# Will this change to a Trainium2 kernel pass its check?

The kernel runs 3 model parts in a row (lintf, moonenc, read2) on the 8 cores of one Trainium2 chip. It is written with Tile and Bass and kept as a source tree under src/, which a build step joins into one file. The check builds it, runs it in the instruction-level simulator with the race detector on, and compares the outputs with a reference. The source before the change passes.

## The change

~~~diff
--- a/src/lintf/front.py
+++ b/src/lintf/front.py
@@ -74,7 +74,7 @@
         attend.turn(e, 1)
         attend.mix(e, 2)
         attend.turn(e, 2)
-        warm.fill(e, 7, 10, last=True)
+        warm.fill(e, 7, 5, last=True)
     return n
 def run(e, loads, n):
     with exchange.meet(e, [e.sb("mix_r")]) as cc:
--- a/src/lintf/mlp.py
+++ b/src/lintf/mlp.py
@@ -44,7 +44,7 @@
             up(e)
             down(e)
             warm.claim(e, done, 4)
-            warm.fill(e, 4, 8, last=True)
+            warm.fill(e, 4, 2, last=True)
         for k in (0, 1):
             exchange.scatter(cc, sb(f"yr{k}")[:], sb(f"yT{k}")[:], "R p S c t -> S p R c t", slot=k)
     return n
--- a/src/lintf/project.py
+++ b/src/lintf/project.py
@@ -71,7 +71,7 @@
             table.claim(e, done, *units, banks=[4, 5, 6, 7])
             table.flips(e, *units, banks=[4, 5, 6, 7])
             warm.claim(e, done, 0, 4)
-            warm.fill(e, 0, 16, last=True)
+            warm.fill(e, 0, 3, last=True)
         for k in (0, 1):
             exchange.gather(cc, sb(f"h2T_a{k}")[:], sb("h2T")[:, k], "R p c t -> S p R c t", slot=k)
     return last
--- a/src/moonenc/handover.py
+++ b/src/moonenc/handover.py
@@ -1,9 +1,9 @@
 from concourse import mybir
-from src.common import evac, exchange, warm
+from src.common import evac, exchange
 from src.lintf import fold
 from src.moonenc import layer, norm
 from src.read2 import table
-def run(e, units):
+def run(e, mid, units):
     s, sb = e.sem, e.sb
     done = {
         (s("f_ln"), 7): [sb("m_st")[:], sb("m_mv")[:], sb("m_n")[:], sb("m_ga")[:], e.pairs[1][:], sb("m_hT")[:]],
@@ -14,14 +14,13 @@
     with exchange.meet(e, [sb("m_hT_all")], stream="features") as cc:
         with e.tc.tile_critical(name="handover", done=done):
             fold.half(e, 0)
-            warm.claim(e, done, 6)
-            warm.fill(e, 6, 10)
+            table.claim(e, done, *mid, banks=[6, 7], act_only=True)
+            table.flips_on_act(e, mid[0], 0, mid[1], banks=[6, 7])
             e.dve.wait_ge(s("f_y"), 1)
             norm.to_features(e, sb("y0")[:, 0:416], sb("m_hT")[:].rearrange("p t c -> p c t"), sb("m_ga")[:, 0, :], 2, s("f_ln"), 0)
             fold.half(e, 1)
             evac.table(e, mybir.ActivationFunctionType.Exp).then_inc(s("f_spare"), 1)
             table.claim(e, done, *units, banks=[4, 5])
             table.flips(e, *units, banks=[4, 5])
-            warm.fill(e, 6, 12, last=True)
         layer.gather_features(cc, e)
 
--- a/src/moonenc/layer.py
+++ b/src/moonenc/layer.py
@@ -48,7 +48,7 @@
             if units[1]:
                 table.claim(e, done, *units, banks=[0, 1])
                 table.flips(e, *units, banks=[0, 1])
-            warm.fill(e, 2, 8, last=True)
+            warm.fill(e, 2, 2, last=True)
         exchange.scatter(cc, sb("m_mix_r")[:], sb("m_mixT")[:], "R p (S t) -> S p R t", block=True)
     return n
 def block(e, layer, x_name, loads, n, mid, units):
@@ -74,7 +74,7 @@
             n = stream.feed(e, done, loads, n)
             mlp.project(e, x[:, 0:416])
             table.claim(e, done, *mid, banks=[6, 7], act_only=True)
-            table.flips_on_act(e, mid[0], 0, mid[1], banks=[6, 7])
+            table.flips_on_act(e, mid[0], 0, 3, banks=[6, 7])
             norm.to_features(e, sb("m_x")[:], sb("m_h2T")[:104], sb("m_gm")[:, layer, :], 1, s("b_ln"), 1)
             mlp.carry(e, layer)
             warm.claim(e, done, 2)
@@ -82,14 +82,15 @@
             mlp.up(e)
             mlp.down(e, out[:])
             if not last:
-                warm.fill(e, 2, 10)
+                table.flips_on_act(e, mid[0], 3, mid[1] - 3, banks=[6, 7])
             if not last:
                 norm.to_features(e, sb("m_x")[:], sb("m_hT")[:].rearrange("p t c -> p c t"), sb("m_ga")[:, layer + 1, :], 1, s("b_ln"), 8)
             evac.table(e, ACTF.Exp).then_inc(s("b_spare"), 1)
             if units[1]:
+                e.pe.wait_ge(s("u_ev"), mid[1])
                 table.claim(e, done, *units, banks=[6, 7])
                 table.flips(e, *units, banks=[6, 7])
-            warm.fill(e, 2, 14 if last else 16, last=True)
+            warm.fill(e, 2, 2, last=True)
         if last:
             for k, (lo, width) in enumerate(((0, 416), (416, 160))):
                 exchange.gather(cc, got[:, lo : lo + width], out[0:16, 0:width], "R a f -> S (R a) f", slot=k)
--- a/src/read2/gate.py
+++ b/src/read2/gate.py
@@ -55,5 +55,5 @@
         scales(e)
         warm.fill(e, 4, 4)
         hidden(e)
-        warm.fill(e, 4, 14, last=True)
+        warm.fill(e, 4, 10, last=True)
 
--- a/src/read2/readout.py
+++ b/src/read2/readout.py
@@ -108,5 +108,5 @@
             add(e, g)
         e.pe.wait_ge(s("s_pT"), n)
         warm.claim(e, done, 4)
-        warm.fill(e, 4, 44, last=True)
+        warm.fill(e, 4, 30, last=True)
 
--- a/src/schedule.py
+++ b/src/schedule.py
@@ -22,10 +22,10 @@
         consts.table(e)
         n = project.run(e, [*lintf.late(ins), *moonenc.small(ins), *table[2:4]], n, (0, 5))
         n = mlp.run(e, [*moonenc.up(ins, 0), *moonenc.bias(ins), *moonenc.qkv(ins, 0), *table[4:7]], n)
-        handover.run(e, (5, 7))
+        handover.run(e, (5, 2), (7, 5))
         consts.moon(e)
         n = layer.attention(e, [*moonenc.out(ins, 0), *moonenc.down(ins, 0), *table[7:9]], n, (12, 2))
-        n = layer.block(e, 0, "y0", [*moonenc.qkv(ins, 1), *moonenc.out(ins, 1), *read2.gains(ins), *table[9:12]], n, (14, 3), (17, 5))
+        n = layer.block(e, 0, "y0", [*moonenc.qkv(ins, 1), *moonenc.out(ins, 1), *read2.gains(ins), *table[9:12]], n, (14, 5), (19, 3))
         n = layer.attention(e, [*moonenc.up(ins, 1), *moonenc.down(ins, 1)], n, (22, 2))
         ready.settle(e, e.sp)
         n = layer.block(e, 1, "m_x", [*read2.gate(ins), *read2.down(ins)], n, (24, 3), (27, 3))
~~~

## Review

The diff moves table flips onto act in handover.py and layer.py, splits one call of flips_on_act in two, and shortens warm.fill counts. What do claim, flips and flips_on_act in src/read2/table.py wait on and increment, and which banks and units do they index?

~~~text
$ cat -n src/read2/table.py | sed -n '1,80p'
1	from src.common import pipe
2	from src.common.arena import BF
3	UNITS = 30
4	def _unit(e, q, bank):
5	    g, u = divmod(q, 5)
6	    if u < 4:
7	        k, c = 2 * g + u // 2, 2 * (u % 2)
8	        ps = e.bank(bank, [128, 2, 512], BF)
9	        blocks = [(ps[:, n, 128 * b : 128 * b + 128], e.sb(f"tab{k}")[:, b, 128 * (c + n) : 128 * (c + n) + 128]) for n in (0, 1) for b in range(4)]
10	        return blocks, [(e.sb(f"tabT{k}")[:, c : c + 2, :], ps)]
11	    ps = e.bank(bank, [64, 2, 512], BF)
12	    blocks = [(ps[:, n, 128 * b : 128 * b + 128], e.sb(f"tab{2 * g + n}")[:, b, 512:576]) for n in (0, 1) for b in range(4)]
13	    return blocks, [(e.sb(f"tabT{2 * g + n}")[0:64, 4, :], ps[:, n, :]) for n in (0, 1)]
14	def claim(e, done, first, count, banks, act_only=False):
15	    s = e.sem
16	    pieces = sorted({2 * (q // 5) + n for q in range(first, first + count) for n in ((q % 5) // 2,) * (q % 5 < 4) + (0, 1) * (q % 5 == 4)})
17	    kept = [*(e.pairs[p][:] for p in sorted({k // 2 for k in banks})), *(e.sb(f"tabT{k}")[:] for k in pieces)]
18	    if act_only:
19	        done[(s("u_ps"), count)] = [e.sb("ident")[:], *(e.sb(f"tab{k}")[:] for k in pieces)]
20	        done[(s("u_ev"), count)] = kept
21	    else:
22	        done[(s("t_ps"), count)] = [e.sb("ident")[:], *(e.sb(f"tab{k}")[:] for k in pieces)]
23	        for b in (0, 1):
24	            done[(s(f"t_ev{b}"), (count + 1 - b) // 2)] = kept
25	def flips(e, first, count, banks):
26	    s, ring = e.sem, len(banks)
27	    for k in range(count):
28	        blocks, moves = _unit(e, first + k, banks[k % ring])
29	        if k >= ring:
30	            e.pe.wait_ge(s(f"t_ev{k % 2}"), (k - ring) // 2 + 1)
31	        pipe.transposes(e.pe, blocks, e.sb("ident")[:]).then_inc(s("t_ps"), 1)
32	        eng = e.act if k % 2 else e.dve
33	        eng.wait_ge(s("t_ps"), k + 1)
34	        for out, src in moves:
35	            last = eng.copy(out, src) if k % 2 else eng.tensor_copy(out, src)
36	        last.then_inc(s(f"t_ev{k % 2}"), 1)
37	def flips_on_act(e, first, start, count, banks):
38	    s, ring = e.sem, len(banks)
39	    for k in range(start, start + count):
40	        blocks, moves = _unit(e, first + k, banks[k % ring])
41	        if k >= ring:
42	            e.pe.wait_ge(s("u_ev"), k - ring + 1)
43	        pipe.transposes(e.pe, blocks, e.sb("ident")[:]).then_inc(s("u_ps"), 1)
44	        e.act.wait_ge(s("u_ps"), k + 1)
45	        for out, src in moves:
46	            last = e.act.copy(out, src)
47	        last.then_inc(s("u_ev"), 1)
~~~

table.py answers it: claim takes the bank pairs; flips waits on t_ev0 or t_ev1 once k reaches the ring; flips_on_act waits on u_ev. What stands around the calls in src/moonenc/layer.py, and which banks and semaphores do the neighbours there take?

~~~text
$ cat -n src/moonenc/layer.py | sed -n '1,80p'
1	from concourse import mybir
2	from src.common import evac, exchange, stream, warm
3	from src.moonenc import attend, config as C, mlp, norm, qkv
4	from src.read2 import table
5	ACTF = mybir.ActivationFunctionType
6	def attention(e, loads, n, units):
7	    s, sb, tiles = e.sem, e.sb, C.TILES
8	    done = {
9	        (s("a_qkv"), 2): [sb("m_hT_all")[:], sb("mw_qkv")[:]],
10	        (s("a_rot"), 4): [sb("m_rot")[:], sb("m_cos")[:], sb("m_sin")[:]],
11	        (s("a_qk_tp"), 2): [sb("m_qk")[:]],
12	        (s("a_qkT0"), 1): [], (s("a_qkT1"), 1): [], (s("a_s"), 2 * tiles): [],
13	        (s("a_max"), 3 * tiles): [e.pairs[0][:], sb("m_max")[:]],
14	        (s("a_sT"), tiles): [sb("m_qkT")[:], sb("m_negm")[:]],
15	        (s("a_p"), tiles): [e.pairs[1][:], e.pairs[2][:]],
16	        (s("a_mix"), tiles): [sb("m_vaug")[:], *(sb(f"m_pT{k}")[:] for k in range(3))],
17	        (s("a_mixn"), 4): [sb("m_inv")[:]],
18	        (s("a_mix_tp"), 2): [sb("m_mixn")[:]],
19	        (s("a_cp"), 2): [],
20	        (s("a_mixT0"), 1): [sb("m_mixT")[:], e.pairs[3][:]], (s("a_mixT1"), 1): [sb("m_mixT")[:], e.pairs[3][:]],
21	        (s("a_spare"), 1): [sb("spare")[:], sb("power")[:]],
22	    }
23	    with exchange.meet(e, [sb("m_mix_r")]) as cc:
24	        with e.tc.tile_critical(name="moon_attend", done=done):
25	            e.sp.wait_ge(s("a_qkv"), 2)
26	            n = stream.feed(e, done, loads, n)
27	            for b in (0, 1):
28	                qkv.project(e, b)
29	                qkv.rotate(e, b)
30	            warm.claim(e, done, 2)
31	            qkv.flip(e, 0)
32	            qkv.flip(e, 1)
33	            attend.rowmax(e, 0)
34	            for j in range(tiles):
35	                if j + 1 < tiles:
36	                    attend.rowmax(e, j + 1)
37	                attend.weights(e, j)
38	                if j == 5:
39	                    attend.divide(e, 0)
40	                if j > 0:
41	                    attend.mix(e, j - 1)
42	            attend.turn(e, 0)
43	            attend.mix(e, 5)
44	            attend.divide(e, 1)
45	            warm.fill(e, 2, 3)
46	            attend.turn(e, 1)
47	            evac.table(e, ACTF.Gelu_apprx_tanh).then_inc(s("a_spare"), 1)
48	            if units[1]:
49	                table.claim(e, done, *units, banks=[0, 1])
50	                table.flips(e, *units, banks=[0, 1])
51	            warm.fill(e, 2, 8, last=True)
52	        exchange.scatter(cc, sb("m_mix_r")[:], sb("m_mixT")[:], "R p (S t) -> S p R t", block=True)
53	    return n
54	def block(e, layer, x_name, loads, n, mid, units):
55	    s, sb, x, last = e.sem, e.sb, e.sb(x_name), layer == C.LAYERS - 1
56	    out = sb("m_y") if last else sb("m_x")
57	    got = sb("r_x") if last else sb("m_hT_all")
58	    chain = 8 if last else 15
59	    done = {
60	        (s("b_o"), 1): [sb("m_mix_r")[:], sb("mw_o")[:]],
61	        (s("b_ln"), chain): [x[:], sb("m_st")[:], sb("m_mv")[:], sb("m_n")[:], sb("m_gm")[:], e.pairs[0][:]],
62	        (s("b_xb"), 1): [sb("m_bdown")[:]],
63	        (s("b_up"), 3): [sb("mw_up")[:], sb("m_h2T")[:]],
64	        (s("b_hid"), 3): [e.pairs[1][:], e.pairs[2][:]],
65	        (s("b_dn"), 1): [sb("m_hid")[:], sb("mw_down")[:]],
66	        (s("b_y"), 1): [sb("m_xb")[:], sb("m_x")[:], out[:], e.pairs[2][:]],
67	    }
68	    done[(s("b_spare"), 1)] = [sb("spare")[:], sb("power")[:]]
69	    if not last:
70	        done[(s("b_ln"), chain)] += [sb("m_x")[:], sb("m_ga")[:], sb("m_hT")[:]]
71	    with exchange.meet(e, [got], sems=2) as cc:
72	        with e.tc.tile_critical(name="moon_block", done=done):
73	            e.sp.wait_ge(s("b_o"), 1)
74	            n = stream.feed(e, done, loads, n)
75	            mlp.project(e, x[:, 0:416])
76	            table.claim(e, done, *mid, banks=[6, 7], act_only=True)
77	            table.flips_on_act(e, mid[0], 0, mid[1], banks=[6, 7])
78	            norm.to_features(e, sb("m_x")[:], sb("m_h2T")[:104], sb("m_gm")[:, layer, :], 1, s("b_ln"), 1)
79	            mlp.carry(e, layer)
80	            warm.claim(e, done, 2)
~~~

The lines of table.py gave the waits. What does src/moonenc/handover.py hold before the change: which pairs does done list, and what precedes and follows the two fills on bank 6?

~~~text
$ cat -n src/moonenc/handover.py | sed -n '1,30p'
1	from concourse import mybir
2	from src.common import evac, exchange, warm
3	from src.lintf import fold
4	from src.moonenc import layer, norm
5	from src.read2 import table
6	def run(e, units):
7	    s, sb = e.sem, e.sb
8	    done = {
9	        (s("f_ln"), 7): [sb("m_st")[:], sb("m_mv")[:], sb("m_n")[:], sb("m_ga")[:], e.pairs[1][:], sb("m_hT")[:]],
10	        (s("f_ps"), 2): [sb("yr0")[:], sb("yr1")[:]],
11	        (s("f_y"), 2): [sb("y0")[:], sb("xb")[:], e.pairs[0][:]],
12	        (s("f_spare"), 1): [sb("spare")[:], sb("power")[:]],
13	    }
14	    with exchange.meet(e, [sb("m_hT_all")], stream="features") as cc:
15	        with e.tc.tile_critical(name="handover", done=done):
16	            fold.half(e, 0)
17	            warm.claim(e, done, 6)
18	            warm.fill(e, 6, 10)
19	            e.dve.wait_ge(s("f_y"), 1)
20	            norm.to_features(e, sb("y0")[:, 0:416], sb("m_hT")[:].rearrange("p t c -> p c t"), sb("m_ga")[:, 0, :], 2, s("f_ln"), 0)
21	            fold.half(e, 1)
22	            evac.table(e, mybir.ActivationFunctionType.Exp).then_inc(s("f_spare"), 1)
23	            table.claim(e, done, *units, banks=[4, 5])
24	            table.flips(e, *units, banks=[4, 5])
25	            warm.fill(e, 6, 12, last=True)
26	        layer.gather_features(cc, e)
~~~

handover.py showed that done lists pairs 0 and 1 and that both bank-6 fills sit after warm.claim; layer.py stopped at line 80 just before the tail. What do lines 80 to 110 of layer.py hold around the second flips and the fills?

~~~text
$ cat -n src/moonenc/layer.py | sed -n '80,115p'
80	            warm.claim(e, done, 2)
81	            warm.fill(e, 2, 4)
82	            mlp.up(e)
83	            mlp.down(e, out[:])
84	            if not last:
85	                warm.fill(e, 2, 10)
86	            if not last:
87	                norm.to_features(e, sb("m_x")[:], sb("m_hT")[:].rearrange("p t c -> p c t"), sb("m_ga")[:, layer + 1, :], 1, s("b_ln"), 8)
88	            evac.table(e, ACTF.Exp).then_inc(s("b_spare"), 1)
89	            if units[1]:
90	                table.claim(e, done, *units, banks=[6, 7])
91	                table.flips(e, *units, banks=[6, 7])
92	            warm.fill(e, 2, 14 if last else 16, last=True)
93	        if last:
94	            for k, (lo, width) in enumerate(((0, 416), (416, 160))):
95	                exchange.gather(cc, got[:, lo : lo + width], out[0:16, 0:width], "R a f -> S (R a) f", slot=k)
96	        else:
97	            gather_features(cc, e)
98	    return n
99	def gather_features(cc, e):
100	    exchange.gather(cc, e.sb("m_hT_all")[:].rearrange("p (r t) c -> p r t c", r=8), e.sb("m_hT")[:], "R p t c -> S p R t c")
~~~

The layer.py lines read so far also left semaphore counts open. Where are the names u_ps, u_ev, t_ps, t_ev and f_spare declared, cleared or waited on across src, so that counts carried from one critical block to the next can be checked?

~~~text
$ grep -rnE 'u_ps|u_ev|t_ps|t_ev|f_spare|flips_on_act|def sem|sem_clear|\.clear\(' src
src/common/env.py:14:    def sem(self, name):
src/common/sems.py:7:    "pe5": "in_mix_tp a_mix_tp u_ps",
src/common/sems.py:17:    "act4": "in_sums a_cp u_ev",
src/common/sems.py:18:    "act3": "o_spare f_spare a_spare b_spare",
src/moonenc/handover.py:12:        (s("f_spare"), 1): [sb("spare")[:], sb("power")[:]],
src/moonenc/handover.py:22:            evac.table(e, mybir.ActivationFunctionType.Exp).then_inc(s("f_spare"), 1)
src/moonenc/layer.py:77:            table.flips_on_act(e, mid[0], 0, mid[1], banks=[6, 7])
src/read2/table.py:19:        done[(s("u_ps"), count)] = [e.sb("ident")[:], *(e.sb(f"tab{k}")[:] for k in pieces)]
src/read2/table.py:20:        done[(s("u_ev"), count)] = kept
src/read2/table.py:22:        done[(s("t_ps"), count)] = [e.sb("ident")[:], *(e.sb(f"tab{k}")[:] for k in pieces)]
src/read2/table.py:24:            done[(s(f"t_ev{b}"), (count + 1 - b) // 2)] = kept
src/read2/table.py:30:            e.pe.wait_ge(s(f"t_ev{k % 2}"), (k - ring) // 2 + 1)
src/read2/table.py:31:        pipe.transposes(e.pe, blocks, e.sb("ident")[:]).then_inc(s("t_ps"), 1)
src/read2/table.py:33:        eng.wait_ge(s("t_ps"), k + 1)
src/read2/table.py:36:        last.then_inc(s(f"t_ev{k % 2}"), 1)
src/read2/table.py:37:def flips_on_act(e, first, start, count, banks):
src/read2/table.py:42:            e.pe.wait_ge(s("u_ev"), k - ring + 1)
src/read2/table.py:43:        pipe.transposes(e.pe, blocks, e.sb("ident")[:]).then_inc(s("u_ps"), 1)
src/read2/table.py:44:        e.act.wait_ge(s("u_ps"), k + 1)
src/read2/table.py:47:        last.then_inc(s("u_ev"), 1)
~~~

The listing showed that src/common/sems.py maps several names to one physical semaphore: pe5 for u_ps and act4 for u_ev. The position of the fills in handover.py and layer.py is known, but not what a fill writes. In src/common/warm.py, what does fill write, which semaphore does it increment, and what does claim add to done?

~~~text
$ cat -n src/common/warm.py | sed -n '1,30p'
1	def fill(e, bank, n, last=False):
2	    mask = e.sb("mask3")[:].rearrange("p b t -> p (b t)")
3	    for _ in range(n):
4	        product = e.pe.matmul(e.bank(bank, [128, 384]), e.sb("ident")[:], mask, start=True, stop=True)
5	    if last:
6	        product.then_inc(e.sem("warm"), 1)
7	def claim(e, done, *banks):
8	    done[(e.sem("warm"), 1)] = [e.sb("ident")[:], e.sb("mask3")[:], *(e.pairs[p][:] for p in sorted({k // 2 for k in banks}))]
~~~

warm.py increments warm once. The handover lines show fold.half ahead of the new act flips. What do the two halves in src/lintf/fold.py put on each engine, and which banks and semaphores do they take?

~~~text
$ cat -n src/lintf/fold.py | sed -n '1,60p'
1	from concourse import mybir
2	from src.common import pipe
3	ALU = mybir.AluOpType
4	def half(e, k):
5	    ps, yr = e.bank(k, [96, 512]), e.sb(f"yr{k}")
6	    for c in range(4):
7	        last = pipe.accumulate(e.pe, ps[:, 128 * c : 128 * c + 128], [(yr[:, r, c, :], e.sb("ident")[:]) for r in range(8)])
8	    last.then_inc(e.sem("f_ps"), 1)
9	    e.dve.wait_ge(e.sem("f_ps"), k + 1)
10	    cols = slice(512 * k, 512 * k + 512)
11	    e.dve.tensor_tensor(e.sb("y0")[:, cols], ps, e.sb("xb")[:, cols], ALU.add).then_inc(e.sem("f_y"), 1)
~~~

fold.half uses banks 0 and 1 and f_y. In layer.py the moved flips stand between mlp.down and norm.to_features, whose bodies are not printed. What does src/moonenc/mlp.py put on the tensor and scalar engines in project, carry, up and down, and in which banks?

~~~text
$ cat -n src/moonenc/mlp.py | sed -n '1,70p'
1	from concourse import mybir
2	from src.common import pipe
3	from src.moonenc import config as C
4	ALU, ACTF = mybir.AluOpType, mybir.ActivationFunctionType
5	def project(e, x):
6	    ps = e.bank(0, [96, 416])
7	    pipe.accumulate(e.pe, ps, [(e.sb("m_mix_r")[:, r, :], e.sb("mw_o")[:, r, :]) for r in range(8)]).then_inc(e.sem("b_o"), 1)
8	    e.dve.wait_ge(e.sem("b_o"), 1)
9	    e.dve.tensor_tensor(e.sb("m_x")[:], ps, x, ALU.add).then_inc(e.sem("b_ln"), 1)
10	    e.dve.wait_ge(e.sem("b_ln"), 1)
11	def carry(e, layer):
12	    e.pool.wait_ge(e.sem("b_ln"), 8)
13	    e.pool.tensor_tensor(e.sb("m_xb")[:], e.sb("m_x")[:], e.sb("m_bdown")[:, layer, :], ALU.add).then_inc(e.sem("b_xb"), 1)
14	def up(e):
15	    w, h = e.sb("mw_up"), e.sb("m_h2T")
16	    e.pe.wait_ge(e.sem("b_ln"), 8)
17	    for k, (lo, hi) in enumerate(((0, 5), (5, 10), (10, 13))):
18	        ps = e.bank(2 + k, [128, hi - lo, 96])
19	        for m in range(lo, hi):
20	            last = pipe.accumulate(e.pe, ps[:, m - lo, :], [(w[: 104 + (c == 3), c, m::13], h[: 104 + (c == 3), c, :]) for c in range(C.KC)])
21	        last.then_inc(e.sem("b_up"), 1)
22	        e.act.wait_ge(e.sem("b_up"), k + 1)
23	        e.act.activation(e.sb("m_hid")[:, lo:hi, :], ps, ACTF.Gelu_apprx_tanh).then_inc(e.sem("b_hid"), 1)
24	def down(e, out):
25	    ps, hid, w = e.bank(5, [96, 416]), e.sb("m_hid"), e.sb("mw_down")
26	    for m in range(C.MC):
27	        if m % 5 == 0:
28	            e.pe.wait_ge(e.sem("b_hid"), m // 5 + 1)
29	        last = e.pe.matmul(ps, hid[:, m, :], w[:, m, :], start=m == 0, stop=m == C.MC - 1)
30	    last.then_inc(e.sem("b_dn"), 1)
31	    e.dve.wait_ge(e.sem("b_dn"), 1)
32	    e.dve.wait_ge(e.sem("b_xb"), 1)
33	    e.dve.tensor_tensor(out, ps, e.sb("m_xb")[:], ALU.add).then_inc(e.sem("b_y"), 1)
34	    e.dve.wait_ge(e.sem("b_y"), 1)
~~~

mlp uses banks 0 and 2 to 5. The call of norm.to_features in handover.py and the one at layer.py line 87 follow the moved flips. What waits and banks does src/moonenc/norm.py use, and does it put instructions on the scalar engine that could wait behind the flips?

~~~text
$ cat -n src/moonenc/norm.py | sed -n '1,60p'
1	from concourse import mybir
2	from src.common import norms, pipe
3	from src.common.arena import BF
4	from src.moonenc import config as C
5	ALU = mybir.AluOpType
6	def to_features(e, x, out, gain, bank, sem, n):
7	    v, mv, rows = e.dve, e.sb("m_mv")[:], e.sb("m_n")
8	    norms.moments(v, x, e.sb("m_st")[:], mv, sem, n)
9	    e.pool.wait_ge(sem, n + 2)
10	    norms.rstd(e.pool, mv, C.EPS, e.sb("power")[:], sem, n + 2)
11	    v.wait_ge(sem, n + 4)
12	    norms.normalize(v, rows[:], x, mv).then_inc(sem, 1)
13	    ps = e.bank(bank, [104, 4, 96], BF)
14	    e.pe.wait_ge(sem, n + 5)
15	    pipe.transposes(e.pe, [(ps[:, c, :], rows[:, c::4]) for c in range(C.KC)], e.sb("ident")[:]).then_inc(sem, 1)
16	    v.wait_ge(sem, n + 6)
17	    v.tensor_tensor(out, ps, gain.unsqueeze(2).to_broadcast([104, 4, 96]), ALU.mult).then_inc(sem, 1)
~~~

norm stays off the scalar engine. Is pair 3, with bank 7, truly finished at its listed value in src/lintf/mlp.py before the handover flips?

~~~text
$ cat -n src/lintf/mlp.py | sed -n '1,50p'
1	from concourse import mybir
2	from src.common import exchange, pipe, stream, warm
3	from src.lintf import config as C
4	ACTF = mybir.ActivationFunctionType
5	def up(e):
6	    pe, w = e.pe, e.sb("w_mup")
7	    for u in range(8):
8	        n, m = divmod(u, 4)
9	        ps, hT = e.bank(4 + u % 4, [128, 8, 48]), e.sb(f"h2T_a{n}")
10	        if u > 3:
11	            pe.wait_ge(e.sem("m_gelu"), u - 3)
12	        pipe.accumulate(pe, ps, [(w[:, c, m::4], hT[:, :, c, :]) for c in range(C.KC)]).then_inc(e.sem("m_up"), 1)
13	        e.act.wait_ge(e.sem("m_up"), u + 1)
14	        out = e.sb("hidT")[:, m, C.HALF * n : C.HALF * n + C.HALF].rearrange("p (r t) -> p r t", r=8)
15	        e.act.activation(out, ps, ACTF.Gelu_apprx_tanh, bias=e.sb("vec2")[:, C.BUP + m : C.BUP + m + 1]).then_inc(e.sem("m_gelu"), 1)
16	def down(e):
17	    pe, hid, w = e.pe, e.sb("hidT"), e.sb("w_mdown")
18	    for d in range(16):
19	        c, n = divmod(d, 2)
20	        ps = e.bank(d % 4, [128, 384])
21	        pe.wait_ge(e.sem("m_gelu"), 4 * n + 4)
22	        if c > 1:
23	            pe.wait_ge(e.sem(f"m_y{n}"), c - 1)
24	        half = slice(C.HALF * n, C.HALF * n + C.HALF)
25	        pipe.accumulate(pe, ps, [(w[:, m, 128 * c : 128 * c + 128], hid[:, m, half]) for m in range(C.MC)]).then_inc(e.sem("m_dn"), 1)
26	        out, src = e.sb(f"yT{c // 4}")[:, :, c % 4, 48 * n : 48 * n + 48], ps.rearrange("p (s t) -> p s t", s=8)
27	        eng = e.act if n else e.dve
28	        eng.wait_ge(e.sem("m_dn"), d + 1)
29	        (eng.copy(out, src) if n else eng.tensor_copy(out, src)).then_inc(e.sem(f"m_y{n}"), 1)
30	def run(e, loads, n):
31	    s, sb = e.sem, e.sb
32	    done = {
33	        (s("m_up"), 4): [sb("h2T_a0")[:]],
34	        (s("m_up"), 8): [sb("h2T_a1")[:], sb("w_mup")[:]],
35	        (s("m_gelu"), 8): [sb("vec2")[:], e.pairs[2][:], e.pairs[3][:]],
36	        (s("m_y0"), 4): [sb("yT0")[:]], (s("m_y1"), 4): [sb("yT0")[:]],
37	        (s("m_dn"), 16): [sb("hidT")[:], sb("w_mdown")[:]],
38	        (s("m_y0"), 8): [sb("yT1")[:], e.pairs[0][:], e.pairs[1][:]], (s("m_y1"), 8): [sb("yT1")[:], e.pairs[0][:], e.pairs[1][:]],
39	    }
40	    with exchange.meet(e, [sb("yr0"), sb("yr1")], sems=2) as cc:
41	        with e.tc.tile_critical(name="lintf_mlp", done=done):
42	            e.sp.wait_ge(s("m_up"), 1)
43	            n = stream.feed(e, done, loads, n)
44	            up(e)
45	            down(e)
46	            warm.claim(e, done, 4)
47	            warm.fill(e, 4, 8, last=True)
48	        for k in (0, 1):
49	            exchange.scatter(cc, sb(f"yr{k}")[:], sb(f"yT{k}")[:], "R p S c t -> S p R c t", slot=k)
50	    return n
~~~

In src/lintf/mlp.py the last fill ends the critical section, and two exchange.scatter calls follow it. pe5 and act4 are shared, so the section after the handover matters. Which lines increment and await a_mix_tp, a_cp, in_mix_tp and in_sums, and on which engines?

~~~text
$ grep -rnE 'a_mix_tp|a_cp|in_mix_tp|in_sums|_mix_tp|_cp"' src
src/common/sems.py:7:    "pe5": "in_mix_tp a_mix_tp u_ps",
src/common/sems.py:17:    "act4": "in_sums a_cp u_ev",
src/moonenc/layer.py:18:        (s("a_mix_tp"), 2): [sb("m_mixn")[:]],
src/moonenc/layer.py:19:        (s("a_cp"), 2): [],
src/moonenc/attend.py:49:    pipe.transposes(e.pe, [(flat[:, t - lo, :], rows[:, t, :]) for t in range(lo, hi)], e.sb("ident")[:]).then_inc(e.sem("a_mix_tp"), 1)
src/moonenc/attend.py:51:    eng.wait_ge(e.sem("a_mix_tp"), b + 1)
src/moonenc/qkv.py:28:    e.act.copy(e.sb("m_vaug")[:, tiles, 0 : C.E], ps[:, :, 2, :]).then_inc(e.sem("a_cp"), 1)
src/moonenc/qkv.py:32:    e.pe.wait_ge(e.sem("a_cp"), b + 1)
src/lintf/norm_in.py:26:    a.activation(e.sb(f"hn{i + 1}")[:], _tile(e, i), ACTF.Square, accum_out=sm[:, 1:2]).then_inc(e.sem("in_sums"), 1)
src/lintf/norm_in.py:27:    p.wait_ge(e.sem("in_sums"), i // 2 + 1)
src/lintf/front.py:10:        (s("in_sums"), 2): [],
src/lintf/front.py:24:        (s("in_mix_tp"), 3): [sb("mixn")[:]],
src/lintf/attend.py:60:    pipe.transposes(pe, [(flat[:, t, :], mixn[:, t, :]) for t in (0, 1)], e.sb("ident")[:]).then_inc(e.sem("in_mix_tp"), 1)
src/lintf/attend.py:61:    e.act.wait_ge(e.sem("in_mix_tp"), g + 1)
~~~

The sharers of act4 all increment from act, and attend.py line 49 raises a_mix_tp on the tensor engine. Does the changed kernel pass the check?

## Verdict

1. The change splits the handover flips into units 5-6 on act (banks 6, 7) and 7-11 (banks 4, 5), splits block 0 into five act flips and three others, and shortens fills.
2. Banks in block: mlp.py uses 0 and 2-5, norm 1, the fill 2. Flips k=2, 3, 4 wait for u_ev 1, 2, 3 (table.py 42). The following flips reuse banks 6 and 7; the new PE wait for u_ev mid[1] closes this: 3+2=5 in block 0, 3 in block 1.
3. Banks in handover: fold 0-1, norm 2, units 4-5, act flips 6-7. Pair 3 finished earlier under m_gelu 8 (mlp.py 35); attention gets it through u_ev 2.
4. Counts: u_ps shares pe5, u_ev act4. The other increments come from PE and act too.
5. Order: act takes the second part after the gelus, and PE issues it after down; no wait points backwards. Norm has pool, DVE and PE only in the lines read.
6. Memory: tab7 and tab8 load in attention, tab2-4 before the handover.
7. Fills: each keeps one last increment; the handover lost claim and fill together, and ident stays listed.
8. Heaviest risk: bank 6/7 reuse, closed by step 2. Open: the exchange.meet handshake under new timing, likely harmless.

Forecast: passes.

## The check

~~~text
tile_stack_lintf_moonenc_read2.py: 40 modules, 1413 lines
Relative error of output 0 in the simulator: 3.107e-03
Relative error of output 1 in the simulator: 3.566e-03
Relative error of output 2 in the simulator: 8.875e-03
1 passed
~~~

## What the pass rests on

The run passed with relative errors 3.107e-03, 3.566e-03 and 8.875e-03, so the reuse of banks 6 and 7 held behind the new PE wait on u_ev. Does docs say whether the race detector judges by recorded waits or by simulated times?

~~~text
$ grep -rnE '[Rr]ace detector|RaceCondition|SemaphoreRace|race detection' docs
(library or docs, not printed)
~~~

The matches answer only in part: 02-psum.md line 206 says that the detector flags unordered accesses of two engines to one PSUM bank and quadrant, and nothing shown names simulated times. With the PE wait on u_ev taken out of layer.py, does the detector report units 17 and 18 against the later flips on banks 6 and 7?

In block 0 the act copies of units 17 and 18 read banks 7 and 6 and bring u_ev to 4 and 5. PE has waited only for u_ev 3 (table.py line 42) when the following table.flips writes bank 6 and then bank 7, since k below the ring waits for nothing. The norm in between has waits on pool, DVE and PE only in the lines read. Without the wait for mid[1], the transposes of unit 19 into bank 6 are likely unordered with act's copy of unit 18, so the kernel should fail with a data race.

~~~diff
--- a/src/moonenc/layer.py
+++ b/src/moonenc/layer.py
@@ -87,7 +87,6 @@
                 norm.to_features(e, sb("m_x")[:], sb("m_hT")[:].rearrange("p t c -> p c t"), sb("m_ga")[:, layer + 1, :], 1, s("b_ln"), 8)
             evac.table(e, ACTF.Exp).then_inc(s("b_spare"), 1)
             if units[1]:
-                e.pe.wait_ge(s("u_ev"), mid[1])
                 table.claim(e, done, *units, banks=[6, 7])
                 table.flips(e, *units, banks=[6, 7])
             warm.fill(e, 2, 2, last=True)
~~~

Data race: the race detector likely stops the run in block 0 with an unordered PE transpose into PSUM pair 3, bank 6 or 7, against an act copy that reads the same bank.

~~~text
tile_stack_lintf_moonenc_read2.py: 40 modules, 1412 lines
E   concourse.bass_interp.WorkerRaceCondition: Worker process crashed during simulation: 1 (exit code 1), 2 (exit code 1), 3 (exit code 1), 4 (exit code 1), 5 (exit code 1), 6 (exit code 1), 7 (exit code 1), 8 (exit code 1)
E   Worker 1 raised bass_rust.PsumBankConflict: PSUM bank conflict (core 0): PE WRITE(pair3) and the earlier Activation READ(pair3) both use PSUM bank 6, partitions 0-31, and nothing orders them: the earlier instruction is Activation instruction #92 and engine PE is only synchronized with Activation instructions through #90. Two engines may not access one 2048-byte PSUM bank within the same 32-partition quadrant at the same time, reads included and whether or not their bytes overlap (here partitions 0-127 on Activation and 0-63 on PE): the bank is one single-ported RAM per partition and the hardware does not arbitrate. On trn2 the NEFF runs to completion and NRT reports TRAINIUM_NC_ERROR_TYPE_PSUM_COLLISION (NRT_EXEC_COMPLETED_WITH_ERR, code 1004), a colliding read can return corrupted data and a colliding Activation or DVE write is mostly dropped; measured for every pairing of a PE write, an Activation read or write and a DVE read or write in one block, clean across quadrants and across banks. Order the two with a semaphore wait, or put them on different banks. (neuron-cc's schedule
E   Prior Instruction I-1921 : ACT TensorCopy wait:S[pe5]>=12 out=[dt.bfloat16@timed_kernel/tabT7_757_set+1024:[[2560, 128], [1, 1024]]] in=[dt.bfloat16@pair3_set:[[2048, 128], [1, 1024]]]  update:S[act4]++1 layer=timed_kernel
E   Current Instruction I-1939 :  PE Matmult out=[dt.bfloat16@pair3_set:[[2048, 64], [1, 128]]] in=[dt.bfloat16@timed_kernel/ident_96_set:[[128, 128], [1, 128]], dt.bfloat16@timed_kernel/tab6_974_set+512:[[2304, 128], [1, 64]]] start_tensor_calc=True stop_tensor_calc=True is_transpose=True tile_size=(128, 64) tile_position=(0, 0)  layer=timed_kernel
E   Prior READ AP: PhysicalAccessPattern(ap=[[2048, 128], [1, 1024]], offset=0, dtype=dt.bfloat16, dynamic_ap_info=None, memref='pair3', memsetref='pair3_set', shape_register=None, bass_ap=None)
E   Current WRITE AP: PhysicalAccessPattern(ap=[[2048, 64], [1, 128]], offset=0, dtype=dt.bfloat16, dynamic_ap_info=None, memref='pair3', memsetref='pair3_set', shape_register=None, bass_ap=None)
E   Prior Instruction Traceback:
E     File "test_sim_stack_lintf_moonenc_read2.py", line 1161, in test_tile_stack_lintf_moonenc_read2
E       _rtest()
E     File "test_sim_stack_lintf_moonenc_read2.py", line 867, in test_tile_stack_lintf_moonenc_read2
E       _ret = tile_stack_lintf_moonenc_read2_kernel(tc, ins, outs)
E     File "src/main.py:8, in tile_stack_lintf_moonenc_read2_kernel
E       schedule__run(tc, ins, outs)
E     File "src/schedule.py:28, in schedule__run
E       n = moonenc_layer__block(e, 0, "y0", [*moonenc_plan__qkv(ins, 1), *moonenc_plan__out(ins, 1), *read2_plan__gains(ins), *table[9:12]], n, (14, 5), (19, 3))
E     File "src/moonenc/layer.py:85, in moonenc_layer__block
E       read2_table__flips_on_act(e, mid[0], 3, mid[1] - 3, banks=[6, 7])
E     File "src/read2/table.py:46, in read2_table__flips_on_act
E       last = e.act.copy(out, src)
E   Current Instruction Traceback:
E     File "test_sim_stack_lintf_moonenc_read2.py", line 1161, in test_tile_stack_lintf_moonenc_read2
E       _rtest()
E     File "test_sim_stack_lintf_moonenc_read2.py", line 867, in test_tile_stack_lintf_moonenc_read2
E       _ret = tile_stack_lintf_moonenc_read2_kernel(tc, ins, outs)
E     File "src/main.py:8, in tile_stack_lintf_moonenc_read2_kernel
E       schedule__run(tc, ins, outs)
E     File "src/schedule.py:28, in schedule__run
E       n = moonenc_layer__block(e, 0, "y0", [*moonenc_plan__qkv(ins, 1), *moonenc_plan__out(ins, 1), *read2_plan__gains(ins), *table[9:12]], n, (14, 5), (19, 3))
E     File "src/moonenc/layer.py:91, in moonenc_layer__block
E       read2_table__flips(e, *units, banks=[6, 7])
E     File "src/read2/table.py:31, in read2_table__flips
E       common_pipe__transposes(e.pe, blocks, e.sb("ident")[:]).then_inc(s("t_ps"), 1)
E     File "src/common/pipe.py:11, in common_pipe__transposes
E       last = pe.transpose(out, src, ident[:n, :n])
E   (The other workers' errors are in this exception's `raised`, and on stderr.)
1 failed
~~~

## Why

In src/moonenc/layer.py, block 0 now puts act's copies of units 17 and 18 out of pair3 after the gelus, where the b_hid waits in src/moonenc/mlp.py do not cover them; before the change both units belonged to the later table.flips. The added PE wait for u_ev to reach mid[1], here 5, orders both copies before table.flips refills banks 6 and 7. With that line removed, the run stopped with PsumBankConflict: PE's write to bank 6 followed act's read #92, while PE was synchronized only through #90. The runs do not isolate the handover flips, the shortened fills or the same wait in block 1.

Block 0's refill of banks 6 and 7 held where a PE wait covered act's last copy before it, through b_hid before the change and u_ev after, and failed where PE's waits stopped short.

Read before the verdict: src/read2/table.py:1-80, src/moonenc/layer.py:1-80, src/moonenc/handover.py:1-30, src/moonenc/layer.py:80-115, src/common/warm.py:1-30, src/lintf/fold.py:1-60, src/moonenc/mlp.py:1-70, src/moonenc/norm.py:1-60, src/lintf/mlp.py:1-50.
